# Will this change to a Trainium2 kernel pass its check?

The kernel runs 3 model parts in a row (fnetl, yuan, dsdec) on the 8 cores of one Trainium2 chip. It is written with Tile and Bass and kept as a source tree under src/, which a build step joins into one file. The check builds it, runs it in the instruction-level simulator with the race detector on, and compares the outputs with a reference. The source before the change passes.

## The change

~~~diff
--- a/src/common/pe.py
+++ b/src/common/pe.py
@@ -7,4 +7,9 @@
         nc.tensor.matmul(out, lhsT=lhsT, rhs=rhs, start=opens, stop=True, skip_group_check=True)
 def flip(nc, out, block, ident):
     nc.tensor.transpose(out, block, ident)
+def keep_warm(nc, a, n):
+    bank = a.bank((128, 4, 128))
+    ones = a["ones"][:].unsqueeze(1).to_broadcast([128, 4, 128])
+    for _ in range(n):
+        nc.tensor.matmul(bank[:], lhsT=a["ident"][:], rhs=ones, start=True, stop=True)
 
--- a/src/common/places.py
+++ b/src/common/places.py
@@ -1,32 +1,33 @@
 PLACES = {
-    "ones": 0, "d_new": 256, "d_mix": 256, "d_pall": 256, "f_sin_t": 1280, "y_cos": 1280, "y_pta": 1280,
-    "y_sqa": 1280, "y_h2a": 1280, "d_qn": 1280, "d_krrow": 1280, "d_p": 1280, "y_stb": 1408, "y_sin": 1920,
-    "d_h": 2432, "y_mask": 2560, "vec_rows": 2816, "d_qr": 3200, "d_krraw": 3200, "d_rope_vec": 3328, "d_pnew": 3392,
-    "f_cos_d.3": 3584, "y_twice": 3584, "f_cen": 3584, "y_xallb": 3584, "y_partb0": 6400, "f_w_down.0": 7680,
-    "y_n": 7680, "d_hid": 11136, "d_yT": 11136, "y_rot": 11776, "y_xa": 11776, "y_wg.0": 12032, "y_partb1": 12032,
-    "y_recvb0": 16768, "d_y": 16768, "y_wg.1": 17536, "y_recvb1": 21504, "y_wg.2": 23040, "d_h4": 26240,
-    "y_tail": 26240, "y_wg.3": 28544, "d_x4": 30336, "y_rows": 31872, "d_part": 33408, "y_wu.0": 34048,
-    "ident": 39552, "y_wo.0": 39808, "d_wo.0": 39808, "d_wo.1": 41856, "d_qrp": 43904, "d_pdiag": 43904,
-    "y_wu.2": 44096, "f_g_b": 49600, "y_mixa": 49600, "d_wo.3": 49600, "y_mixb": 49856, "y_sta": 50880,
-    "y_wu.3": 51648, "f_w_down.1": 57152, "y_wd.0": 57152, "f_w_up.0": 61248, "y_wd.1": 63296, "f_w_up.1": 65344,
-    "f_all0": 69440, "y_wd.2": 69440, "f_xT0": 74560, "y_cos_rows": 75200, "y_cos_rest": 75456, "power": 75584,
-    "f_all1": 75648, "y_wd.3": 75648, "f_xT1": 80768, "y_sin_rows": 81408, "y_sin_rest": 81664, "f_recv0": 81792,
-    "y_h": 81792, "d_lat.0": 81792, "d_wd.0": 81792, "f_recv1": 87040, "d_wd.1": 87936, "d_lat.1": 89984,
-    "y_hall": 92288, "d_opart": 94080, "f_cos_d.0": 97408, "f_part0": 97408, "y_xb": 98176, "parts_in": 99200,
-    "d_turn": 101504, "d_rope_rows": 101760, "vec_raw": 102016, "f_b_b": 102528, "d_which": 105344, "y_wq.0": 105408,
-    "y_ptb": 105408, "d_latT.0": 105408, "d_wu.2": 105408, "y_wk.0": 109504, "d_pT": 110912, "d_wd.2": 110912,
-    "f_cos_d.1": 113600, "f_hid": 113600, "y_mallb": 113600, "d_lat.2": 113600, "d_wd.3": 117056, "f_cos_d.2": 117696,
-    "y_wo.1": 121792, "d_latT.1": 121792, "d_wu.0": 123200, "y_wk.1": 125888, "d_wuk": 125888, "y_sqb": 125888,
-    "d_ctx": 128704, "onesf": 129984, "y_wv.0": 130496, "d_wq.0": 130496, "d_wg.0": 130496, "y_wq.1": 134592,
-    "d_wg.1": 136000, "d_wq.1": 136640, "y_wv.1": 138688, "d_krT": 141504, "d_newT": 141568, "vec": 142784,
-    "f_sin_d.0": 142976, "y_stalla": 142976, "f_y": 143232, "y_hid": 143232, "f_part1": 145280, "y_v": 145280,
-    "f_sin_d.1": 147072, "d_wuv": 147072, "y_malla": 149120, "d_latT.2": 149120, "d_wu.3": 149120,
-    "f_sin_d.2": 151168, "y_res": 151168, "y_q": 152448, "y_k": 153728, "f_res": 155264, "y_hsend": 156672,
-    "y_wu.1": 157312, "f_sin_d.3": 162816, "y_rsend": 162816, "d_wo.2": 162816, "y_xalla": 164864, "d_rope": 166912,
-    "d_wg.2": 166912, "y_resin": 167168, "d_wkv": 167168, "f_x.0": 168448, "d_rotn": 169600, "f_x.1": 170496,
-    "d_wg.3": 172416, "f_x.2": 172544, "d_wukT": 172672, "f_x.3": 174592, "d_gc": 174720, "y_pa": 175744,
-    "f_cos_t": 176640, "f_x.4": 177920, "d_ctxall": 177920, "y_stallb": 178304, "d_x": 179328, "vec_blocks": 180096,
-    "f_own": 180288, "d_sq": 180288, "d_rotT": 181056, "d_wu.1": 181056, "f_mixed": 182336, "f_n": 184896,
-    "d_ql": 187200, "d_qsend": 187968, "f_turned": 188544, "d_qrecv": 188544,
+    "d_rope": 0, "d_wg.3": 0, "d_part": 0, "f_xT3": 256, "f_cen": 256, "y_v": 256, "d_wukT": 256, "d_krrow": 256,
+    "d_krraw": 384, "f_all0": 576, "y_tail": 768, "d_yT": 768, "d_y": 1536, "y_pta": 1792, "y_sqa": 1792,
+    "y_h2a": 2304, "y_stb": 2304, "y_k": 2560, "f_cos_d.1": 3136, "y_twice": 3136, "d_h": 3328, "y_pa": 4096,
+    "y_hsend": 4352, "y_mixa": 4352, "y_ptb": 4608, "d_qn": 4864, "y_rsend": 4992, "d_qr": 4992, "y_xb": 5504,
+    "y_sin": 6272, "y_sqb": 6528, "d_wo.2": 6528, "d_hid": 6528, "d_x4": 6848, "y_n": 6912, "d_turn": 7232,
+    "f_xT1": 7488, "y_res": 7552, "f_sin_d.2": 7808, "f_hid": 7808, "d_h4": 8384, "y_rows": 8384, "d_wo.3": 8576,
+    "y_sta": 8832, "y_q": 9088, "d_wkv": 10624, "d_wg.0": 10624, "f_cos_d.2": 11904, "f_part3": 12928,
+    "y_mixb": 13056, "d_rotn": 13056, "y_malla": 14080, "y_sin_rest": 16000, "d_qrp": 16128, "d_pdiag": 16128,
+    "d_opart": 16128, "d_which": 16320, "f_mixed": 16384, "d_wq.0": 16384, "d_newT": 16384, "d_krT": 16448,
+    "d_wg.2": 16896, "f_all3": 18944, "f_x.0": 21504, "d_p": 22400, "d_mix": 22400, "y_recvb1": 22400, "d_gc": 22528,
+    "y_rot": 23552, "vec_rows": 23808, "vec_raw": 24320, "d_rope_vec": 24448, "y_wu.2": 24512, "f_x.1": 30016,
+    "f_part1": 30016, "y_wd.1": 30016, "f_sin_d.0": 32064, "f_part2": 32576, "y_sin_rows": 36160, "d_qrecv": 36160,
+    "y_recvb0": 36160, "f_xT2": 36416, "y_wu.3": 36736, "y_partb0": 40896, "y_wu.1": 42240, "f_x.2": 47744,
+    "parts_in": 47744, "f_g_b": 49792, "f_own": 51840, "y_wv.1": 53888, "y_xa": 53888, "d_lat.0": 54144,
+    "d_wd.2": 54144, "y_wk.0": 57984, "y_cos_rows": 62080, "y_wo.1": 62336, "d_x": 62336, "d_latT.1": 63104,
+    "d_wu.3": 63104, "y_wo.0": 66432, "d_pT": 68608, "d_ctx": 70144, "f_w_up.1": 70528, "f_part0": 70528,
+    "y_wd.0": 71296, "f_b_b": 74624, "f_xT0": 76672, "y_cos_rest": 76992, "d_rope_rows": 77120, "y_wg.2": 77440,
+    "d_pall": 77440, "d_qsend": 82944, "y_wg.0": 83520, "y_partb1": 83584, "ones": 89024, "y_hall": 89280,
+    "d_rotT": 89280, "d_wu.0": 89280, "f_x.4": 94400, "y_cos": 94400, "y_xalla": 95424, "f_turned": 96448,
+    "d_wuv": 97472, "f_cos_t": 98048, "onesf": 99520, "y_wu.0": 100032, "f_recv2": 105536, "y_stalla": 105536,
+    "y_h": 105792, "d_lat.2": 105792, "d_wd.1": 105792, "f_sin_d.1": 108224, "f_res": 112320, "y_mask": 113728,
+    "y_wg.3": 113984, "y_wv.0": 119488, "y_wd.2": 119488, "f_x.3": 123584, "power": 125632, "vec": 125696,
+    "f_w_down.0": 125888, "y_xallb": 125888, "f_all1": 129984, "f_sin_t": 132544, "y_wq.0": 134080, "y_wd.3": 134080,
+    "f_cos_d.0": 138176, "d_wuk": 140224, "d_wo.1": 140224, "f_cos_d.3": 142272, "d_ctxall": 142272,
+    "y_mallb": 142656, "d_latT.2": 142656, "d_wu.2": 142656, "f_recv3": 146368, "f_all2": 149056, "f_y": 150848,
+    "y_hid": 150848, "f_w_up.0": 151616, "y_stallb": 154688, "ident": 155712, "f_w_down.1": 155968, "d_wq.1": 155968,
+    "d_wg.1": 155968, "f_n": 160064, "vec_blocks": 162112, "f_recv0": 162304, "d_sq": 162304, "d_wo.0": 163072,
+    "y_wg.1": 165120, "d_new": 170624, "d_wd.3": 170624, "d_pnew": 171648, "d_ql": 171840, "y_wq.1": 172608,
+    "d_lat.1": 172608, "y_resin": 176704, "d_wd.0": 176768, "f_sin_d.3": 177984, "d_latT.0": 180800,
+    "f_recv1": 182080, "d_wu.1": 182912, "y_wk.1": 184768,
 }
 
--- a/src/dsdec/plan.py
+++ b/src/dsdec/plan.py
@@ -18,12 +18,12 @@
     p.add("d_latT", (P, B, CT, S), ("y_gu", "d_in", "d_q"), "d_attn", parts=B)
     p.add("d_rotn", (P, B, ST, ROT), "d_in", "d_q")
     p.add("d_rotT", (ROT, B, S), "d_q", "d_attn")
-    p.add("d_wuk", (P, CT, HEADS, P), "y_attn", "y_gu")
+    p.add("d_wuk", (P, CT, HEADS, P), "f_out", "y_gu")
     p.add("d_wukT", (P, HEADS, C), "y_gu", "d_q")
-    p.add("d_wuv", (P, CT, HEADS, P), "y_attn", "d_mix")
-    p.add("d_wq", (P, KT, HEADS * 192), "y_attn", "d_q", parts=2)
-    p.add("d_wkv", (P, KT * KVC + P - KVC), "y_attn", "d_q")
-    p.add("d_gc", (B, C), "y_attn", "d_kv")
+    p.add("d_wuv", (P, CT, HEADS, P), "f_out", "d_mix")
+    p.add("d_wq", (P, KT, HEADS * 192), "f_out", "d_q", parts=2)
+    p.add("d_wkv", (P, KT * KVC + P - KVC), "y_qkv", "d_q")
+    p.add("d_gc", (B, C), "f_out", "d_kv")
     p.add("d_wo", (P, HEADS, D), "d_in", "d_mix", parts=4, axis=2)
     p.add("d_wg", (P, KT, HIDC), ("d_kv", "d_kv", "d_attn", "d_attn"), "d_gu", parts=4)
     p.add("d_wu", (P, KT, HIDC), "d_ctx", "d_gu", parts=4)
@@ -75,8 +75,10 @@
     s.add("d_gc", ins["dsdec_g_c"].rearrange("(o d) -> o d", o=1).to_broadcast([B, C]))
 def output(s, ins):
     by_columns(s, ins, "d_wo", "dsdec_w_o", 2, 4)
-def mlp(s, ins):
+def gate_weights(s, ins):
     by_block(s, ins, "d_wg", "dsdec_w_gate", 2)
+def up_weights(s, ins):
     by_block(s, ins, "d_wu", "dsdec_w_up", 2)
+def down_weights(s, ins):
     by_columns(s, ins, "d_wd", "dsdec_w_down", 6, 4)
 
--- a/src/fnetl/config.py
+++ b/src/fnetl/config.py
@@ -7,7 +7,7 @@
 DT = D // 128
 HT = HIDC // 128
 HALF = T // 2
-CHUNKS = 2
+CHUNKS = 4
 PAD = 128 - ROWS
 KC = DT // CHUNKS
 
--- a/src/fnetl/finish.py
+++ b/src/fnetl/finish.py
@@ -4,12 +4,14 @@
 from src.common.pe import weave
 from src.fnetl.config import CHUNKS, DT, KC, ROWS
 def add_up(nc, a, waits):
-    halves = [a.bank((P, KC, P)) for _ in range(CHUNKS)]
+    halves = [a.bank((P, 4, P)) for _ in range(2)]
     block = lambda name, i: a[name][:, ROWS * i : ROWS * i + P]
-    weave(nc, [(bank[:, j, :], block("f_res", KC * c + j), a["ident"][:], j == 0) for c, bank in enumerate(halves) for j in range(KC)])
-    for c, bank in enumerate(halves):
+    weave(nc, [(halves[k // 4][:, k % 4, :], block("f_res", k), a["ident"][:], k % 4 == 0) for k in range(DT)])
+    for c in range(CHUNKS):
         waits[c]()
-        weave(nc, [(bank[:, j, :], block(f"f_recv{c}", KC * r + j), a["ident"][:], False) for j in range(KC) for r in range(8)])
+        for j in range(KC):
+            k = KC * c + j
+            weave(nc, [(halves[k // 4][:, k % 4, :], block(f"f_recv{c}", KC * r + j), a["ident"][:], False) for r in range(8)])
     return halves
 def pads(nc, a):
     nc.gpsimd.memset(a["f_res"][:, DT * ROWS :], 0.0)
@@ -19,7 +21,7 @@
     nc = tc.nc
     halves = add_up(nc, a, waits)
     mean, rstd = layer_stats(nc, a, pool, [b[:ROWS].rearrange("p j c -> p (j c)") for b in halves], ROWS, EPS)
-    natural = lambda name, c: a[name][:].rearrange("t (p k) -> t p k", k=DT)[:, :, KC * c : KC * c + KC]
+    natural = lambda name, c: a[name][:].rearrange("t (p k) -> t p k", k=DT)[:, :, 4 * c : 4 * c + 4]
     for c, bank in enumerate(halves):
         rows = bank[:ROWS].rearrange("t k p -> t p k")
         nc.vector.scalar_tensor_tensor(natural("f_cen", c), rows, mean, natural("f_g_b", c), ALU.subtract, ALU.mult)
--- a/src/schedule.py
+++ b/src/schedule.py
@@ -1,10 +1,11 @@
 from concourse import bass
 from src.common import consts
 from src.common.arena import Arena, Plan, Scratch
-from src.common.base import BF16, ENGINES
+from src.common.base import BF16, ENGINES, F32
 from src.common.exchange import exchange
 from src.common.first import to_first
 from src.common.ordering import Filler
+from src.common.pe import keep_warm
 from src.common.softmax import normalized
 from src.common.stream import Stream
 from src.dsdec import attend as dattend, cache, newkey, output, query, tables as dtables
@@ -50,6 +51,7 @@
         tables.masks(tc, a)
         dtables.build(tc, a)
         tables.ropes(tc, a)
+        keep_warm(nc, a, 12)
         fmlp.up(tc, a, gated_waits(s, ex, 0, "x1", a[f"f_all{CHUNKS - 1}"][:], "f_dft"))
         s.advance("f_up")
         for c in range(CHUNKS):
@@ -61,27 +63,31 @@
             qkv.fold(tc, a, "y_wq", k)
         ffinish.run(tc, a, pool, gated_waits(s, ex, CHUNKS, "parts", fmlp.received(a, CHUNKS - 1), "f_down"))
         enter.scaled(tc, a, pool)
-        ex.send(4, a["y_hall"][:], a["y_hsend"][:], GATHER, "R p k t -> S p R k t")
+        ex.send(2 * CHUNKS, a["y_hall"][:], a["y_hsend"][:], GATHER, "R p k t -> S p R k t")
         enter.residual(tc, a)
-        ex.send(5, a["y_resin"][:].rearrange("p r m t -> p r (m t)"), a["y_rsend"][:].rearrange("p s d m t -> p (s d) (m t)"), TO_EACH, "R p S x -> S p R x")
+        ex.send(2 * CHUNKS + 1, a["y_resin"][:].rearrange("p r m t -> p r (m t)"), a["y_rsend"][:].rearrange("p s d m t -> p (s d) (m t)"), TO_EACH, "R p S x -> S p R x")
         for w in "kv":
             for k in range(8):
                 qkv.fold(tc, a, f"y_w{w}", k)
-        for i in (4, 5):
-            ex.wait(i)
-        to_first(tc, ex, 6, y0[:, :], lambda r: y0[80 * r : 80 * r + 80, :], a["f_y"][:])
+        for i in (0, 1):
+            ex.wait(2 * CHUNKS + i)
+        to_first(tc, ex, 2 * CHUNKS + 2, y0[:, :], lambda r: y0[80 * r : 80 * r + 80, :], a["f_y"][:])
+    keep_warm(nc, a, 14)
     s.gate("y0", a["y_hall"][:], "f_out")
 def mlp_pieces(tc, a, ex, pool):
+    nc = tc.nc
     def project():
         ex.wait(2)
         oproj.run(tc, a, "b")
         ex.send(3, a["y_xallb"][:], a["y_xb"][:], GATHER, "R p m t -> S p R m t")
         ex.send(4, a["y_stallb"][:], a["y_stb"][:], GATHER, "R p t -> S (R p) t")
-    def scale():
+    def stats():
         ex.wait(3)
         ex.wait(4)
-        ymlp.scale_input(tc, a, pool, "b")
-    mlp, banks = [project, scale], {}
+        banks["rms"] = pool.tile([128, 256], F32, name="y_rmsb")
+        nc.scalar.copy(banks["rms"][:], ymlp.rms(tc, a, pool, "b")[:])
+    banks = {}
+    mlp = [project, stats] + [lambda i=i: ymlp.scale(tc, a, "b", banks["rms"], ymlp.SLOTS[4 * i : 4 * i + 4]) for i in range(4)]
     for j in range(6):
         mlp += [lambda j=j: ymlp.gate_b(tc, a, banks, j), lambda j=j: ymlp.up_b(tc, a, pool, banks, j)]
     return Filler(mlp + [lambda r=r, m=m: ymlp.down_b(tc, a, r, m) for m in range(2) for r in range(8)])
@@ -108,6 +114,7 @@
     attend.last_mix(nc, a, attend.last_weights(nc, a, pool, bank))
     ex.send(0, a["y_malla"][:], a["y_mixa"][:], GATHER, "R p m t -> S p R m t")
     attention.take(3)
+    keep_warm(nc, a, 8)
     s.advance("y_attn")
     ex.wait(0)
     oproj.run(tc, a, "a")
@@ -115,18 +122,19 @@
     ex.send(5, a["y_stalla"][:], a["y_sta"][:], GATHER, "R p t -> S (R p) t")
     attention.rest()
     ex.send(2, a["y_mallb"][:], a["y_mixb"][:], GATHER, "R p m t -> S p R m t")
+    keep_warm(nc, a, 8)
     s.advance("y_o")
     ex.wait(1)
     ex.wait(5)
     s.gate("x2", a["y_xalla"][:], "y_o")
-    ymlp.scale_input(tc, a, pool, "a")
+    ymlp.scale(tc, a, "a", ymlp.rms(tc, a, pool, "a"), ymlp.SLOTS)
     ymlp.gate_up_a(tc, a, pool)
-    cached.take(2)
+    cached.take(1)
     s.advance("y_gu")
     ymlp.down_a(tc, a)
     ex.send(6, a["parts_in"][:], a["y_pa"][:], GATHER, "R p k t -> S p R k t")
     mlp.take(1)
-    cached.take(3)
+    cached.take(4)
     s.advance("y_down")
     ex.wait(6)
     s.gate("x3", a["parts_in"][:], "y_down")
@@ -137,7 +145,7 @@
     query.run(tc, a, lambda: cached.take(2))
     ex.send(7, a["d_qrecv"][:], a["d_qsend"][:], TO_EACH, "R p S x -> S p R x")
     cached.rest()
-    mlp.take(1)
+    mlp.take(3)
     s.advance("d_q")
     ex.wait(7)
     s.gate("query", a["d_qrecv"][:], "d_q")
@@ -148,6 +156,7 @@
         dattend.scores(nc, a, banks, lo)
     newkey.columns(tc, a)
     dattend.scores(nc, a, banks, 1024)
+    mlp.take(1)
     s.advance("d_kv")
     normalized(nc, pool, banks, ROWS, SCALE)
     mlp.take(3)
@@ -158,13 +167,15 @@
     s.advance("d_ctx")
     mlp.take(3)
     ex.wait(8)
+    s.gate("ctx", a["d_ctxall"][:], "d_ctx")
     output.mix(tc, a)
     ex.send(9, a["parts_in"][:], a["d_opart"][:], GATHER, "R p k t -> S p R k t")
-    mlp.take(6)
+    mlp.take(4)
     s.advance("d_mix")
     ex.wait(9)
+    s.gate("x4", a["parts_in"][:], "d_mix")
 def ends(tc, a, s, ex, pool, mlp, y1, outs):
-    output.gate_up(tc, a, pool, lambda: mlp.take(4), lambda: mlp.take(2))
+    output.gate_up(tc, a, pool, lambda: mlp.take(7), lambda: mlp.take(2))
     s.advance("d_gu")
     output.down(tc, a)
     to_first(tc, ex, 3, a["d_pall"][:], lambda r: a["d_pall"][:, r], a["d_part"][:])
@@ -185,9 +196,9 @@
     yplan.gate_weights(s, ins)
     s.mark("y0")
     yplan.up_weights(s, ins)
+    dplan.projections(s, ins)
+    s.mark("x2")
     yplan.down_weights(s, ins)
-    s.mark("x2")
-    dplan.projections(s, ins)
     dplan.latents(s, ins, 0)
     dplan.latents(s, ins, 1)
     s.mark("x3")
@@ -195,7 +206,11 @@
     dplan.ropes(s, ins)
     dplan.output(s, ins)
     s.mark("query")
-    dplan.mlp(s, ins)
+    dplan.gate_weights(s, ins)
+    s.mark("ctx")
+    s.mark("x4")
+    dplan.up_weights(s, ins)
+    dplan.down_weights(s, ins)
 def program(tc, ins, outs):
     nc = tc.nc
     with tc.tile_pool(name="arena", bufs=1) as sbuf, tc.tile_pool(name="banks", bufs=8, space=bass.MemoryType.PSUM) as psum, tc.tile_pool(name="small", bufs=2) as small, tc.tile_pool(name="work", bufs=1) as work:
--- a/src/yuan/mlp.py
+++ b/src/yuan/mlp.py
@@ -6,7 +6,7 @@
 from src.yuan.config import BULK, D, GROUPS, HID, KT, T
 H2 = {"a": "y_h2a", "b": "y_xallb"}
 SLOTS = [(r, m) for r in range(8) for m in range(2)]
-def scale_input(tc, a, pool, g):
+def rms(tc, a, pool, g):
     nc = tc.nc
     n = GROUPS[g][1]
     rows, cols = min(n, P), (n + P - 1) // P
@@ -15,10 +15,11 @@
         chain(nc, total[:, i : i + 1], [(a[f"y_stall{g}"][:, P * i : P * i + rows], a["onesf"][:8, 0:1])])
     compact = pool.tile([rows, cols], F32, name=f"y_rms{g}")
     rsqrt(nc, a, compact[:], total[:], 1.0 / D, EPS)
-    everywhere = spread(nc, a, pool, compact, n)
-    for r, m in SLOTS:
+    return spread(nc, a, pool, compact, n)
+def scale(tc, a, g, everywhere, slots):
+    for r, m in slots:
         gain = column(a, "yuan_g_m", 2 * block_of(r) + m)
-        nc.vector.scalar_tensor_tensor(a[H2[g]][:, r, m, :], a[f"y_xall{g}"][:, r, m, :], gain, everywhere[:], ALU.mult, ALU.mult)
+        tc.nc.vector.scalar_tensor_tensor(a[H2[g]][:, r, m, :], a[f"y_xall{g}"][:, r, m, :], gain, everywhere[:], ALU.mult, ALU.mult)
 def products(nc, a, w, out, g, j):
     chain(nc, out, ((a.at(w, 2 * block_of(r) + m)[:, HID[j] : HID[j] + P], a[H2[g]][:, r, m, :]) for r, m in SLOTS))
 def gate_up_a(tc, a, pool):
--- a/src/yuan/plan.py
+++ b/src/yuan/plan.py
@@ -16,7 +16,7 @@
     p.add("y_wo", (P, KT, 256), "start", "y_down", parts=2)
     p.add("y_wg", (P, KT, HIDC), "start", "d_mix", parts=4)
     p.add("y_wu", (P, KT, HIDC), "start", "d_mix", parts=4)
-    p.add("y_wd", (P, 6, D), "f_out", "d_down", parts=4, axis=2)
+    p.add("y_wd", (P, 6, D), ("y_qkv", "y_qkv", "y_attn", "y_attn"), "d_down", parts=4, axis=2)
     for n in ("y_cos", "y_sin"):
         p.add(f"{n}_rows", (P, 2, 64), "start", "f_up")
         p.add(f"{n}_rest", (64, 64), "start", "f_up")
~~~

## Review

The change gives new offsets to the tiles in PLACES, raises CHUNKS from 2 to 4 in fnetl, adds keep_warm matmuls and splits the scale step. This read asks how lines 1 to 80 of src/schedule.py order the phases, sends, waits and gates of fnetl.

~~~text
$ cat -n src/schedule.py | sed -n '1,80p'
1	from concourse import bass
2	from src.common import consts
3	from src.common.arena import Arena, Plan, Scratch
4	from src.common.base import BF16, ENGINES
5	from src.common.exchange import exchange
6	from src.common.first import to_first
7	from src.common.ordering import Filler
8	from src.common.softmax import normalized
9	from src.common.stream import Stream
10	from src.dsdec import attend as dattend, cache, newkey, output, query, tables as dtables
11	from src.dsdec import plan as dplan
12	from src.dsdec.config import ROWS, SCALE
13	from src.fnetl import dft, finish as ffinish, mlp as fmlp
14	from src.fnetl import plan as fplan
15	from src.fnetl.config import CHUNKS
16	from src.yuan import attend, enter, finish as yfinish, mlp as ymlp, oproj, qkv, tables
17	from src.yuan import plan as yplan
18	STAGES = ("start", "f_dft", "f_up", "f_down", "f_out", "y_qkv", "y_attn", "y_o", "y_gu", "y_down",
19	          "d_in", "d_q", "d_kv", "d_attn", "d_ctx", "d_mix", "d_gu", "d_down", "b_rows", "d_out", "end")
20	GATHER, TO_EACH = "repeat", "rearrange"
21	def make_plan():
22	    p = Plan(STAGES)
23	    consts.plan(p, "start", "end")
24	    fplan.buffers(p)
25	    yplan.buffers(p)
26	    dplan.buffers(p)
27	    p.place()
28	    return p
29	def gated_waits(s, ex, first, mark, ap, stage):
30	    def last():
31	        ex.wait(first + CHUNKS - 1)
32	        s.gate(mark, ap, stage)
33	    return [lambda c=c: ex.wait(first + c) for c in range(CHUNKS - 1)] + [last]
34	def fnetl(tc, a, s, pool, ins, y0):
35	    nc = tc.nc
36	    outs_of = [a[f"f_all{c}"][:] for c in range(CHUNKS)] + [fmlp.received(a, c) for c in range(CHUNKS)]
37	    outs_of += [a["y_hall"][:], a["y_resin"][:], y0[:, :]]
38	    with exchange(tc, outs_of, len(outs_of)) as ex:
39	        dft.turn_tables(nc, a)
40	        dft.mix_positions(nc, a)
41	        halves = dft.mix_features(nc, a)
42	        consts.widen(tc, a)
43	        dft.norm(nc, a, pool, halves)
44	        for c in range(CHUNKS):
45	            dft.turn_norm(nc, a, c)
46	            ex.send(c, a[f"f_all{c}"][:], a[f"f_xT{c}"][:], GATHER, "R p k t -> S p R k t")
47	        dft.residual(nc, a)
48	        s.advance("f_dft")
49	        consts.turn_blocks(tc, a)
50	        tables.masks(tc, a)
51	        dtables.build(tc, a)
52	        tables.ropes(tc, a)
53	        fmlp.up(tc, a, gated_waits(s, ex, 0, "x1", a[f"f_all{CHUNKS - 1}"][:], "f_dft"))
54	        s.advance("f_up")
55	        for c in range(CHUNKS):
56	            fmlp.down(tc, a, c)
57	            flat = a[f"f_part{c}"][:].rearrange("p s k t -> p s (k t)")
58	            ex.send(CHUNKS + c, fmlp.received(a, c), flat, TO_EACH, "R p S x -> S p R x")
59	        s.advance("f_down")
60	        for k in range(8):
61	            qkv.fold(tc, a, "y_wq", k)
62	        ffinish.run(tc, a, pool, gated_waits(s, ex, CHUNKS, "parts", fmlp.received(a, CHUNKS - 1), "f_down"))
63	        enter.scaled(tc, a, pool)
64	        ex.send(4, a["y_hall"][:], a["y_hsend"][:], GATHER, "R p k t -> S p R k t")
65	        enter.residual(tc, a)
66	        ex.send(5, a["y_resin"][:].rearrange("p r m t -> p r (m t)"), a["y_rsend"][:].rearrange("p s d m t -> p (s d) (m t)"), TO_EACH, "R p S x -> S p R x")
67	        for w in "kv":
68	            for k in range(8):
69	                qkv.fold(tc, a, f"y_w{w}", k)
70	        for i in (4, 5):
71	            ex.wait(i)
72	        to_first(tc, ex, 6, y0[:, :], lambda r: y0[80 * r : 80 * r + 80, :], a["f_y"][:])
73	    s.gate("y0", a["y_hall"][:], "f_out")
74	def mlp_pieces(tc, a, ex, pool):
75	    def project():
76	        ex.wait(2)
77	        oproj.run(tc, a, "b")
78	        ex.send(3, a["y_xallb"][:], a["y_xb"][:], GATHER, "R p m t -> S p R m t")
79	        ex.send(4, a["y_stallb"][:], a["y_stb"][:], GATHER, "R p t -> S (R p) t")
80	    def scale():
~~~

Lines 34-73 of src/schedule.py show fnetl with 2*CHUNKS+3 exchange outputs, which becomes 11 with four chunks. The same lines leave open how weight transfers are marked. This read asks where the marks and the weight queue stand in the last part of src/schedule.py, and how the pools are opened.

~~~text
$ cat -n src/schedule.py | sed -n '160,230p'
160	    ex.wait(8)
161	    output.mix(tc, a)
162	    ex.send(9, a["parts_in"][:], a["d_opart"][:], GATHER, "R p k t -> S p R k t")
163	    mlp.take(6)
164	    s.advance("d_mix")
165	    ex.wait(9)
166	def ends(tc, a, s, ex, pool, mlp, y1, outs):
167	    output.gate_up(tc, a, pool, lambda: mlp.take(4), lambda: mlp.take(2))
168	    s.advance("d_gu")
169	    output.down(tc, a)
170	    to_first(tc, ex, 3, a["d_pall"][:], lambda r: a["d_pall"][:, r], a["d_part"][:])
171	    mlp.take(len(mlp.pieces) - 8)
172	    bulk_send(a, ex, 0)
173	    mlp.rest()
174	    s.advance("d_down")
175	    bulk_rows(tc, a, ex, y1, outs)
176	    s.advance("b_rows")
177	    output.final(tc, a, outs[2])
178	def load_order(s, ins):
179	    fplan.loads(s, ins)
180	    yplan.loads(s, ins)
181	    s.mark("x1")
182	    fplan.late_loads(s, ins)
183	    yplan.attention_weights(s, ins)
184	    s.mark("parts")
185	    yplan.gate_weights(s, ins)
186	    s.mark("y0")
187	    yplan.up_weights(s, ins)
188	    yplan.down_weights(s, ins)
189	    s.mark("x2")
190	    dplan.projections(s, ins)
191	    dplan.latents(s, ins, 0)
192	    dplan.latents(s, ins, 1)
193	    s.mark("x3")
194	    dplan.latents(s, ins, 2)
195	    dplan.ropes(s, ins)
196	    dplan.output(s, ins)
197	    s.mark("query")
198	    dplan.mlp(s, ins)
199	def program(tc, ins, outs):
200	    nc = tc.nc
201	    with tc.tile_pool(name="arena", bufs=1) as sbuf, tc.tile_pool(name="banks", bufs=8, space=bass.MemoryType.PSUM) as psum, tc.tile_pool(name="small", bufs=2) as small, tc.tile_pool(name="work", bufs=1) as work:
202	        pool = Scratch(small, work)
203	        a = Arena(tc, make_plan(), sbuf, psum)
204	        s = Stream(tc, a)
205	        load_order(s, ins)
206	        y0 = nc.dram_tensor("y0_all", [640, 1024], BF16)
207	        y1 = nc.dram_tensor("y1_all", [8, 128, 3, 256], BF16)[:, :, :, :]
208	        with tc.manual_schedule(engines=ENGINES):
209	            consts.build(tc, a)
210	            me = nc.gpsimd.partition_id()
211	            nc.gpsimd.dma_start(out=a["f_own"][:], in_=ins["fnetl_x"][bass.ds(me * 80, 80), :])
212	            consts.load(tc, a, ins)
213	            dtables.load(nc, nc.gpsimd, a, ins)
214	            ffinish.pads(nc, a)
215	            s.advance(None)
216	            s.advance("start")
217	            fnetl(tc, a, s, pool, ins, y0)
218	        windows = [a[n][:] for n in ("y_malla", "y_xalla", "y_mallb", "y_xallb", "y_stallb", "y_stalla", "parts_in", "d_qrecv", "d_ctxall")]
219	        with exchange(tc, windows, 10) as ex, tc.manual_schedule(engines=ENGINES):
220	            qkv.run(tc, a, pool)
221	            s.advance("y_qkv")
222	            cached, mlp = Filler(cache.pieces(tc, a)), mlp_pieces(tc, a, ex, pool)
223	            last_tokens(tc, a, s, ex, pool, cached, mlp)
224	            with tc.If(nc.sync.partition_id() == 0):
225	                nc.sync.dma_start(out=outs[0][:, :], in_=y0[:, :])
226	            dsdec(tc, a, s, ex, pool, cached, mlp)
227	        nc.gpsimd.memset(a["d_pall"][:], 0.0)
228	        with exchange(tc, [a["y_recvb0"][:], a["y_recvb1"][:], y1, a["d_pall"][:]], 4) as ex, tc.manual_schedule(engines=ENGINES):
229	            ends(tc, a, s, ex, pool, mlp, y1, outs)
~~~

Lines 178-198 show load_order with marks x1, parts, y0, x2, x3 and query, and lines 199-229 show the pools and two exchanges; fnetl opens another at line 38. PLACES is rewritten by the change, and make_plan calls p.place at lines 21-28. This read asks how src/common/arena.py uses the offsets, checks overlaps by stage and allocates banks.

~~~text
$ cat -n src/common/arena.py | sed -n '1,80p'
1	from src.common.base import BF16, F32, P
2	from src.common.places import PLACES
3	SBUF_BYTES = 188 * 1024
4	BANK_BYTES = 2048
5	BANKS = 8
6	def size_of(dtype):
7	    return 4 if dtype == F32 else 2
8	class Buffer:
9	    def __init__(self, name, shape, dtype, first, last):
10	        self.name, self.shape, self.dtype, self.first, self.last, self.at = name, list(shape), dtype, first, last, None
11	        n = size_of(dtype)
12	        for s in self.shape[1:]:
13	            n *= s
14	        self.bytes = (n + 63) // 64 * 64
15	    def meets(self, other):
16	        return self.first <= other.last and other.first <= self.last
17	class Plan:
18	    def __init__(self, stages):
19	        self.stages = {s: i for i, s in enumerate(stages)}
20	        self.buffers, self.parts = {}, {}
21	    def add(self, name, shape, first, last, dtype=BF16, parts=1, axis=1):
22	        assert name not in self.parts, name
23	        self.parts[name] = parts
24	        shape = list(shape)
25	        if parts > 1:
26	            assert shape[axis] % parts == 0
27	            shape[axis] //= parts
28	        for i in range(parts):
29	            one = f"{name}.{i}" if parts > 1 else name
30	            born = first[i] if isinstance(first, tuple) else first
31	            self.buffers[one] = Buffer(one, shape, dtype, self.stages[born], self.stages[last])
32	    def place(self):
33	        buffers = list(self.buffers.values())
34	        assert PLACES.keys() == self.buffers.keys(), sorted(PLACES.keys() ^ self.buffers.keys())
35	        for b in buffers:
36	            b.at = PLACES[b.name]
37	            assert b.at + b.bytes <= SBUF_BYTES, f"{b.name} ends at {b.at + b.bytes}"
38	        for i, b in enumerate(buffers):
39	            for o in buffers[:i]:
40	                assert not (b.meets(o) and b.at < o.at + o.bytes and o.at < b.at + b.bytes), f"{b.name} and {o.name} collide"
41	    def free_after(self, name):
42	        b = self.buffers[name]
43	        older = [o.last for o in self.buffers.values() if o is not b and o.at < b.at + b.bytes and b.at < o.at + o.bytes and o.last < b.first]
44	        return max(older, default=-1)
45	class Arena:
46	    def __init__(self, tc, plan, sbuf, psum):
47	        self.tc, self.plan, self.sbuf, self.psum, self.tiles = tc, plan, sbuf, psum, {}
48	    def __getitem__(self, name):
49	        if name not in self.tiles:
50	            b = self.plan.buffers[name]
51	            self.tiles[name] = self.sbuf.tile(b.shape, b.dtype, name=name, offset=b.at)
52	        return self.tiles[name]
53	    def at(self, name, k):
54	        parts = self.plan.parts[name]
55	        if parts == 1:
56	            return self[name][:, k]
57	        per = self.plan.buffers[f"{name}.0"].shape[1]
58	        return self[f"{name}.{k // per}"][:, k % per]
59	    def block(self, name, k, b, m):
60	        width = self.plan.buffers[f"{name}.0"].shape[2]
61	        lo = 256 * b % width + m
62	        return self[f"{name}.{256 * b // width}"][:, k, lo : lo + 255 : 2]
63	    def bank(self, shape, dtype=F32, name="bank"):
64	        n = 1
65	        for s in shape[1:]:
66	            n *= s
67	        assert n * size_of(dtype) <= BANK_BYTES and shape[0] <= P
68	        return self.psum.tile(list(shape), dtype, name=name, tag="bank")
69	class Scratch:
70	    def __init__(self, small, work):
71	        self.small, self.work = small, work
72	    def tile(self, shape, dtype, name):
73	        n = size_of(dtype)
74	        for s in shape[1:]:
75	            n *= s
76	        return (self.work if n > 1024 else self.small).tile(shape, dtype, name=name)
~~~

Arena tiles take fixed offsets, and place asserts stage collisions. Lines 69-76 of src/common/arena.py send tiles above 1024 bytes per partition to the work pool and others to the small pool. Exchange outputs grow from 7 to 11 in fnetl by the formula at lines 36-38 of src/schedule.py. This read asks how src/common/exchange.py assigns semaphores, counts increments and indexes the windows.

~~~text
$ cat -n src/common/exchange.py | sed -n '1,80p'
1	from contextlib import contextmanager
2	from src.common.base import ALL
3	class Exchange:
4	    def __init__(self, cc):
5	        self.cc, self.incs = cc, {}
6	    def send(self, i, out, src, kind, pattern):
7	        self.incs[i] = (self.cc.remote_dma_broadcast_einops(out, src, remote_sem=self.cc.sems[i], **{kind: pattern}), out)
8	    def wait(self, i):
9	        inc, out = self.incs[i]
10	        self.cc.wait_inc(self.cc.sems[i], inc, acquire=[out])
11	@contextmanager
12	def exchange(tc, outs, sends):
13	    with tc.collective(replica_groups=ALL, shared_outs=outs, sems=sends) as cc:
14	        yield Exchange(cc)
15	def share(tc, sends):
16	    with exchange(tc, [s[0] for s in sends], len(sends)) as ex:
17	        for i, one in enumerate(sends):
18	            ex.send(i, *one)
19	        for i in range(len(sends)):
20	            ex.wait(i)
~~~

Lines 6-7 of src/common/exchange.py show that each send maps to one semaphore and one window. Still open are the window bytes and the repeated y_rmsb name in the small pool. This read asks which stages and load order src/yuan/plan.py gives to its windows and weights.

~~~text
$ cat -n src/yuan/plan.py | sed -n '1,78p'
1	from src.common.base import BLOCK_AXES, F32, MESH, P
2	from src.common.stream import by_block, by_columns
3	from src.yuan.config import BULK, D, HEADS, HIDC, KT, NEXT, T, TOK
4	SPEC = {
5	    "yuan_w_q": (None, MESH),
6	    "yuan_w_k": (None, MESH),
7	    "yuan_w_v": (None, MESH),
8	    "yuan_w_o": (None, BLOCK_AXES),
9	    "yuan_w_gate": (None, MESH),
10	    "yuan_w_up": (None, MESH),
11	    "yuan_w_down": (MESH, None),
12	}
13	def buffers(p):
14	    for w in "qkv":
15	        p.add(f"y_w{w}", (P, KT, HEADS * P), "start", "y_qkv", parts=2)
16	    p.add("y_wo", (P, KT, 256), "start", "y_down", parts=2)
17	    p.add("y_wg", (P, KT, HIDC), "start", "d_mix", parts=4)
18	    p.add("y_wu", (P, KT, HIDC), "start", "d_mix", parts=4)
19	    p.add("y_wd", (P, 6, D), "f_out", "d_down", parts=4, axis=2)
20	    for n in ("y_cos", "y_sin"):
21	        p.add(f"{n}_rows", (P, 2, 64), "start", "f_up")
22	        p.add(f"{n}_rest", (64, 64), "start", "f_up")
23	        p.add(n, (P, T), "f_up", "y_qkv")
24	    p.add("y_twice", (P, 3, 2, 64), "f_up", "f_up")
25	    p.add("y_rot", (P, P), "start", "y_qkv")
26	    p.add("y_mask", (P, P), "start", "y_o")
27	    p.add("y_n", (80, 1024), "f_out", "f_out")
28	    p.add("y_hsend", (P, 8, TOK), "f_out", "y_qkv")
29	    p.add("y_rsend", (P, 4, 2, 2, TOK), "f_out", "y_qkv")
30	    p.add("y_hall", (P, 8, 8, TOK), "f_dft", "y_qkv")
31	    p.add("y_resin", (P, 8, 2, TOK), "f_dft", "y_qkv")
32	    p.add("y_res", (P, 2, T), "y_qkv", "y_down")
33	    p.add("y_h", (P, 8, T), "y_qkv", "y_qkv")
34	    p.add("y_q", (P, HEADS, T), "y_qkv", "y_o")
35	    p.add("y_k", (P, HEADS, T), "y_qkv", "y_o")
36	    p.add("y_v", (P, 3, HEADS * P), "y_qkv", "y_o")
37	    p.add("y_pta", (P, 3, P), "y_attn", "y_attn")
38	    p.add("y_ptb", (P, HEADS, 2, 256), "y_attn", "y_o")
39	    p.add("y_mixa", (P, HEADS, 64), "y_attn", "y_gu")
40	    p.add("y_mixb", (P, HEADS, 256), "y_attn", "y_down")
41	    for g, n in (("a", 64), ("b", 256)):
42	        stage = {"a": "y_o", "b": "y_down"}[g]
43	        p.add(f"y_x{g}", (P, 2, n), stage, "b_rows")
44	        p.add(f"y_sq{g}", (P, 2, n), stage, stage)
45	        p.add(f"y_st{g}", (1, n), stage, {"a": "y_down", "b": "d_kv"}[g], F32)
46	    p.add("y_h2a", (P, 8, 2, 64), "y_gu", "y_gu")
47	    p.add("y_malla", (P, 8, HEADS, 64), "y_qkv", "y_down")
48	    p.add("y_mallb", (P, 8, HEADS, 256), "y_qkv", "y_down")
49	    p.add("y_xalla", (P, 8, 2, 64), "y_qkv", "d_mix")
50	    p.add("y_xallb", (P, 8, 2, 256), "y_qkv", "d_mix")
51	    p.add("y_stalla", (8, 64), "y_qkv", "d_mix", F32)
52	    p.add("y_stallb", (8, 256), "y_qkv", "d_mix", F32)
53	    p.add("parts_in", (P, 8, KT, NEXT), "y_qkv", "d_gu")
54	    p.add("y_hid", (P, 6, T), "y_gu", "d_down")
55	    p.add("y_pa", (P, KT, NEXT), "y_down", "d_q")
56	    for m in range(2):
57	        p.add(f"y_recvb{m}", (P, 8, BULK), "d_gu", "b_rows")
58	        p.add(f"y_partb{m}", (P, 8, BULK), "d_gu", "d_out")
59	    p.add("y_rows", (P, 3, 256), "b_rows", "b_rows")
60	    p.add("y_tail", (NEXT, D), "b_rows", "b_rows")
61	def loads(s, ins):
62	    for name, key in (("y_cos", "yuan_cos"), ("y_sin", "yuan_sin")):
63	        s.add(f"{name}_rows", ins[key][:256, :].rearrange("(t p) e -> p t e", p=P))
64	        s.add(f"{name}_rest", ins[key][256:, :])
65	def attention_weights(s, ins):
66	    for w in "qkv":
67	        src = ins[f"yuan_w_{w}"].rearrange("(h p k) n -> p h k n", h=2, p=P)
68	        for h in range(2):
69	            s.add(f"y_w{w}.{h}", src[:, h])
70	    src = ins["yuan_w_o"].rearrange("(k p) n -> p k n", p=P)
71	    for h in range(2):
72	        s.add(f"y_wo.{h}", src[:, 8 * h : 8 * h + 8])
73	def gate_weights(s, ins):
74	    by_block(s, ins, "y_wg", "yuan_w_gate", 2)
75	def up_weights(s, ins):
76	    by_block(s, ins, "y_wu", "yuan_w_up", 2)
77	def down_weights(s, ins):
78	    by_columns(s, ins, "y_wd", "yuan_w_down", 6, 4)
~~~

Takes before line 165 become 1, 3, 1, 3, 3 and 4, so 15; six pieces precede the twelve gate and up pieces, so nine run and three reach ends(). y_wg.2 and d_pall share offset 77440, with d_pall cleared at line 227. This read asks whether output.gate_up calls its fillers once each.

~~~text
$ cat -n src/dsdec/output.py | sed -n '1,44p'
1	from src.common.base import ALU, P
2	from src.common.gates import silu_times
3	from src.common.pe import chain
4	from src.common.rows import to_rows
5	from src.dsdec.config import B, CT, HEADS, HID, KT, T
6	from src.dsdec.normed import rms_columns
7	def mix(tc, a):
8	    nc = tc.nc
9	    bank = a.bank((P, HEADS, T))
10	    ctx = a["d_ctxall"][:].rearrange("p r (c b) h -> p r c b h", b=B)
11	    for h in range(HEADS):
12	        out = bank[:, h, :].rearrange("p (r b) -> p r b", b=B)
13	        chain(nc, out, ((a["d_wuv"][:, c, h, :], ctx[:, :, c, :, h]) for c in range(CT)))
14	    nc.vector.tensor_copy(a["d_mix"][:], bank[:])
15	    part = a.bank((P, KT, T))
16	    for o in range(KT):
17	        chain(nc, part[:, o, :], ((a.block("d_wo", h, o // 2, o % 2), a["d_mix"][:, h, :]) for h in range(HEADS)))
18	    nc.vector.tensor_copy(a["d_opart"][:], part[:])
19	def gate_up(tc, a, pool, first, second):
20	    nc = tc.nc
21	    bank = a.bank((P, KT, T))
22	    pairs = [(a["ident"][:], a["d_x"][:])] + [(a["ident"][:], a["parts_in"][:, r, :, :]) for r in range(8)]
23	    chain(nc, bank[:], pairs)
24	    nc.vector.tensor_copy(a["d_x4"][:], bank[:])
25	    rms_columns(nc, a, pool, a["d_x4"][:], a["d_h4"][:], "dsdec_g_m", first)
26	    banks = [a.bank((P, 6, T)) for _ in range(2)]
27	    for bank, w in zip(banks, ("d_wg", "d_wu")):
28	        for j in range(6):
29	            chain(nc, bank[:, j, :], ((a.at(w, k)[:, HID[j] : HID[j] + P], a["d_h4"][:, k, :]) for k in range(KT)))
30	    silu_times(nc, pool, a["d_hid"][:], banks[0][:], banks[1][:], "d_a")
31	    second()
32	def down(tc, a):
33	    nc = tc.nc
34	    part = a.bank((P, KT, T))
35	    for o in range(KT):
36	        chain(nc, part[:, o, :], ((a.block("d_wd", j, o // 2, o % 2), a["d_hid"][:, j, :]) for j in range(6)))
37	    nc.vector.tensor_copy(a["d_part"][:], part[:])
38	def final(tc, a, out):
39	    nc = tc.nc
40	    bank = a.bank((P, KT, T))
41	    chain(nc, bank[:], ((a["ident"][:], a["d_pall"][:, r, :, :]) for r in range(8)))
42	    nc.vector.tensor_tensor(a["d_yT"][:], bank[:], a["d_x4"][:], ALU.add)
43	    to_rows(nc, a, a["d_yT"], a["d_y"], T, (nc.vector.tensor_copy, nc.scalar.copy))
44	    nc.sync.dma_start(out=out[:, :], in_=a["d_y"][:])
~~~

output.gate_up passes first to rms_columns at line 25 and calls second at line 31. Those output.py lines did not show how often rms_columns runs its argument. This read asks how many times src/dsdec/normed.py calls the passed filler, and at what position relative to the normalization.

~~~text
$ cat -n src/dsdec/normed.py | sed -n '1,17p'
1	from src.common.base import ACT, ALU, F32, P
2	from src.common.consts import EPS, columns
3	from src.common.norms import rsqrt, spread
4	from src.common.pe import chain
5	from src.dsdec.config import D, KT, T
6	def rms_columns(nc, a, pool, x, out, gain, meanwhile):
7	    nc.scalar.activation(a["d_sq"][:], x, ACT.Square)
8	    total = a.bank((T, 1))
9	    chain(nc, total[:], ((a["d_sq"][:, k, :], a["ones"][:, 0:1]) for k in range(KT)))
10	    scaled = pool.tile([P, KT, T], F32, name="d_scaled")
11	    g = columns(a, gain).unsqueeze(2).to_broadcast([P, KT, T])
12	    nc.vector.tensor_tensor(scaled[:], x, g, ALU.mult)
13	    r = pool.tile([T, 1], F32, name="d_rms")
14	    rsqrt(nc, a, r[:], total[:], 1.0 / D, EPS)
15	    meanwhile()
16	    everywhere = spread(nc, a, pool, r, T)
17	    nc.vector.tensor_tensor(out, scaled[:], everywhere[:].unsqueeze(1).to_broadcast([P, KT, T]), ALU.mult)
~~~

src/dsdec/normed.py line 15 runs the filler once, so the three late pieces run within gate_up. Arena line 51 passes offset to sbuf.tile. This search asks what the docs say about tiles placed at a given offset.

~~~text
$ grep -rnE '`?offset=`?.{0,60}(tile|byte)|tile\(.{0,60}offset|explicit offset|placed tile|padded_shape|default tag|tag defaults|shares? (a|one) tag' docs
(library or docs, not printed)
~~~

The search pointed to docs/trainium-docs/programming-models/02-tile.md lines 29 to 61 for Tile offsets and tags. This read asks what holds the first write of a tile placed with an offset, and which uses of shared bytes are refused at scheduling.

~~~text
$ cat -n docs/trainium-docs/programming-models/02-tile.md | sed -n '18,92p'
(library or docs, not printed)
~~~

By line 48 of the Tile page, the first write of a tile placed with an offset is held until earlier-written tiles on those bytes are used for the last time; by line 62, an instruction whose input tile and different output tile lie on the same bytes ends the compile in a deadlock. This search asks how manual_schedule treats such waits.

~~~text
$ grep -rnE 'manual_schedule|Deadlock detected|shared_outs' docs/trainium-docs/programming-models/02-tile.md
(library or docs, not printed)
~~~

Still open is the entry to the third exchange with d_pall, y_recvb0 and y_recvb1. This search asks where collective uses shared_outs.

~~~text
$ grep -rnE shared_outs lib/concourse
(library or docs, not printed)
~~~

The search pointed to lib/concourse/tile.py lines 2271 to 2528; line 2429 joins the shared windows. This read asks where the entry places its signal, on which engine, and whether it opens a block.

~~~text
$ cat -n lib/concourse/tile.py | sed -n '2425,2504p'
(library or docs, not printed)
~~~

In lines 2425 to 2504 of lib/concourse/tile.py the first entry signal is issued on gpsimd and has the shared windows in its release= unless group_sizes starts with HBM_PAIR; these lines open no block. Which users it waits for was not shown and stays open, as does the exact SBUF limit. The question is whether the late gate and up pieces are ordered safely.

## Verdict

1. The change moves tiles, uses four fnetl chunks, reorders loads, adds keep_warm and splits the b scaling.
2. Weightiest: takes 1, 3, 1, 3, 3 and 4 give 15; six pieces precede twelve gate and up pieces, so nine run by d_mix. Three run in output.gate_up (normed.py line 15), though plan.py lines 17, 18 and 50 end y_wg, y_wu and y_xallb at d_mix.
3. y_wg.2 and d_pall both start at 77440. schedule.py line 227 clears d_pall before that use. Before, all gate and up pieces had run by the end of d_mix.
4. By the Tile page, the first write of a tile placed with an offset is held until earlier-written tiles on those bytes are used for the last time (line 48); in a manual_schedule region, on an engine whose order is fixed, the compile ends in a deadlock where one of its instructions takes a pool slot that is freed by nothing but a later instruction of that engine (lines 184, 206). The clear and entry signal are on gpsimd, the late reads on tensor, and no read line makes those reads need either. Likely ordered; refusal stays open.
5. Semaphores: 11 outputs, indices 0 to 10 match. Gates ctx and x4 match the marks.
6. y_rmsb now names two tiles of the small pool, which is opened with bufs=2; the SBUF total stays open, likely fitting.
7. Passing weighs most.

Forecast: passes.

## The check

~~~text
tile_stack_fnetl_yuan_dsdec.py: 39 modules, 1478 lines
Relative error of output 0 in the simulator: 3.906e-03
Relative error of output 1 in the simulator: 7.314e-03
Relative error of output 2 in the simulator: 7.977e-03
1 passed
~~~

## What the pass rests on

The check passed, so the three gate and up pieces left for output.gate_up are ordered against d_pall and the exchange windows. This read asks what src/common/first.py does in to_first, which line 170 of src/schedule.py calls on d_pall after gate_up.

~~~text
$ cat -n src/common/first.py | sed -n '1,14p'
1	from concourse import mybir
2	from concourse.replica_groups import get_dma_mask_from_physical, logical_to_physical_core_id
3	CORES_OF_NODE = 128
4	def route(arm):
5	    rank = arm.logical % 8
6	    first = logical_to_physical_core_id(arm.logical - rank, arm.node_id_4) % 8
7	    return rank, first, get_dma_mask_from_physical(arm.pa.phys, arm.pa.phys - arm.pa.pnc + first)
8	def to_first(tc, ex, i, out, slot, src):
9	    cc = ex.cc
10	    for arm in tc.SwitchCoreId([mybir.EngineType.Pool], n=CORES_OF_NODE):
11	        rank, first, mask = route(arm)
12	        cc.remote_dma(slot(rank), src, remote_sem=cc.sems[i], pid=first, routing_id=arm.pa.rid, dma_engine_mask=mask)
13	        if rank == 0:
14	            cc.wait_inc(cc.sems[i], 4 * 16 + 4 * 8, acquire=[out])
~~~

The three late pieces are taken in the changed src/schedule.py. This search asks which lines take mlp pieces, and how they stand against to_first.

~~~text
$ grep -rnE 'mlp\.take|mlp\.rest|d_pall|def ends' src/schedule.py
136:    mlp.take(1)
148:    mlp.take(3)
159:    mlp.take(1)
162:    mlp.take(3)
168:    mlp.take(3)
173:    mlp.take(4)
177:def ends(tc, a, s, ex, pool, mlp, y1, outs):
178:    output.gate_up(tc, a, pool, lambda: mlp.take(7), lambda: mlp.take(2))
181:    to_first(tc, ex, 3, a["d_pall"][:], lambda r: a["d_pall"][:, r], a["d_part"][:])
182:    mlp.take(len(mlp.pieces) - 8)
184:    mlp.rest()
242:        nc.gpsimd.memset(a["d_pall"][:], 0.0)
243:        with exchange(tc, [a["y_recvb0"][:], a["y_recvb1"][:], y1, a["d_pall"][:]], 4) as ex, tc.manual_schedule(engines=ENGINES):
~~~

first.py lines 10 to 14 show a SwitchCoreId on Pool, and line 181 places it after gate_up and before line 182. The three late gate and up pieces run at line 178, ahead of that switch. The question is whether the changed kernel still builds when they move behind it.

Line 178 runs up_b for j = 4, gate_b for j = 5 and up_b for j = 5, the last uses of y_wg and y_wu, before the Pool switch of to_first. The d_pall clear at line 242 and likely the entry signal for y_recvb0 and y_recvb1 can then wait for those uses within one block. With both counts at 0, line 182 takes the pieces after the switch. The clear of d_pall, on the bytes of y_wg.2, would then wait for a matmul that stands behind a switch which itself uses d_pall, so Tile's scheduler should refuse.

~~~diff
--- a/src/schedule.py
+++ b/src/schedule.py
@@ -175,7 +175,7 @@
     ex.wait(9)
     s.gate("x4", a["parts_in"][:], "d_mix")
 def ends(tc, a, s, ex, pool, mlp, y1, outs):
-    output.gate_up(tc, a, pool, lambda: mlp.take(7), lambda: mlp.take(2))
+    output.gate_up(tc, a, pool, lambda: mlp.take(0), lambda: mlp.take(0))
     s.advance("d_gu")
     output.down(tc, a)
     to_first(tc, ex, 3, a["d_pall"][:], lambda r: a["d_pall"][:, r], a["d_part"][:])
~~~

The build should stop with a deadlock from Tile's scheduler: the d_pall clear or the entry signal would wait for slots of y_wg or y_wu whose last readers stand behind the switch of to_first.

~~~text
tile_stack_fnetl_yuan_dsdec.py: 39 modules, 1478 lines
Relative error of output 0 in the simulator: 3.906e-03
Relative error of output 1 in the simulator: 7.314e-03
Relative error of output 2 in the simulator: 7.977e-03
1 passed
~~~

The kernel passed with the late pieces behind the switch, so their place ahead of it is not what makes the build succeed. The changed scale pieces read y_xallb later than stats, which waits for send 3. The question is whether the kernel fails once that wait is gone.

In mlp_pieces the stats piece waits for send 3, which carries y_xallb from the other cores, and the four separate scale pieces read and overwrite y_xallb after it. The wait for send 4 names y_stallb, another window, and another semaphore. Without the wait for send 3, the race detector should report a data race, unless Tile objects at the build or a read check fires first.

~~~diff
--- a/src/schedule.py
+++ b/src/schedule.py
@@ -82,7 +82,6 @@
         ex.send(3, a["y_xallb"][:], a["y_xb"][:], GATHER, "R p m t -> S p R m t")
         ex.send(4, a["y_stallb"][:], a["y_stb"][:], GATHER, "R p t -> S (R p) t")
     def stats():
-        ex.wait(3)
         ex.wait(4)
         banks["rms"] = pool.tile([128, 256], F32, name="y_rmsb")
         nc.scalar.copy(banks["rms"][:], ymlp.rms(tc, a, pool, "b")[:])
~~~

The kernel should fail: likely the race detector reports a RaceCondition on y_xallb between the remote writes of send 3 and the vector engine's scaling; a bad read on those bytes is the second possibility.

~~~text
tile_stack_fnetl_yuan_dsdec.py: 39 modules, 1477 lines
E   concourse.bass_interp.WorkerRaceCondition: Worker process crashed during simulation: 1 (exit code 1), 2 (exit code 1), 3 (exit code 1), 4 (exit code 1), 5 (exit code 1), 6 (exit code 1), 7 (exit code 1), 8 (exit code 1)
E   Worker 1 raised bass_rust.RaceCondition: Multi-core race on y_xallb_1175: prior op issued by core 0, current op issued by core 0 (detected on core 0)
E   READ(y_xallb_1175) without proper synchronization with prior op WRITE(y_xallb_1175) that updates collective_3_88 to 18, but this READ only waited on collective_3_88 >= 16.
E   Prior Instruction I-1893 :  PL RemoteDMABroadcastHostgenTriggerAnt wait:S[DVE_88]>=145 out=[dt.bfloat16@y_xallb_1175_set:[[4096, 128], [1, 4096]]] in=[dt.bfloat16@y_xb_1884_set:[[512, 128], [1, 512]]] contiguous_bytes=1024 remote_sem=114 remote_sem_name=collective_3_88 local_sem_update=SyncUpdate(sync_type='semaphore', id=136, ant_name='DMAHOSTGEN2_88', update_mode='sem-add-imm', update_value=16, update_reg=None) src_stride_d=0 src_stride_i=262144 src_stride_j=0 dst_stride_s=1024 dst_stride_i=262144 dst_stride_j=0 dim_i=128 dim_j=1 dst_shared=False cce=0 cce_dtype=0 replica_group_size=8 port_peer_only=False  layer=timed_kernel
E   Current Instruction I-2254 : DVE TensorScalarPtr wait:S[Activation_88]>=83 out=[dt.bfloat16@y_xallb_1175_set:[[4096, 128], [1, 256]]] in=[dt.bfloat16@y_xallb_1175_set:[[4096, 128], [1, 256]], dt.float32@vec_blocks_409_set:[[48, 128], [1, 1]], dt.float32@y_rmsb_2239_set:[[256, 128], [1, 256]]] op0=AluOpType.mult reverse0=False op1=AluOpType.mult reverse1=False apply_transpose=False is_tensor_scalar_addr=False is_scalar_tensor_tensor=True is_tensor_tensor_scan=False negate_second_output=False  layer=timed_kernel
E   Prior WRITE AP: PhysicalAccessPattern(ap=[[4096, 128], [1, 512]], offset=0, dtype=dt.bfloat16, dynamic_ap_info=None, memref='y_xallb_1175', memsetref='y_xallb_1175_set', shape_register=None, bass_ap=None)
E   Current READ AP: PhysicalAccessPattern(ap=[[4096, 128], [1, 256]], offset=0, dtype=dt.bfloat16, dynamic_ap_info=None, memref='y_xallb_1175', memsetref='y_xallb_1175_set', shape_register=None, bass_ap=None)
E   Shadow view of prior WRITE:1470
E   Shadow view of current READ:1911
E   Prior Instruction Traceback:
E     File "test_sim_stack_fnetl_yuan_dsdec.py", line 1161, in test_tile_stack_fnetl_yuan_dsdec
E       _rtest()
E     File "test_sim_stack_fnetl_yuan_dsdec.py", line 867, in test_tile_stack_fnetl_yuan_dsdec
E       _ret = tile_stack_fnetl_yuan_dsdec_kernel(tc, ins, outs)
E     File "src/main.py:8, in tile_stack_fnetl_yuan_dsdec_kernel
E       schedule__program(tc, ins, outs)
E     File "src/schedule.py:237, in schedule__program
E       schedule__last_tokens(tc, a, s, ex, pool, cached, mlp)
E     File "src/schedule.py:135, in schedule__last_tokens
E       mlp.take(1)
E     File "src/common/ordering.py:8, in take
E       self.pieces.pop(0)()
E     File "src/schedule.py:82, in project
E       ex.send(3, a["y_xallb"][:], a["y_xb"][:], schedule__GATHER, "R p m t -> S p R m t")
E     File "src/common/exchange.py:7, in send
E       self.incs[i] = (self.cc.remote_dma_broadcast_einops(out, src, remote_sem=self.cc.sems[i], **{kind: pattern}), out)
E     File "concourse/tile.py", line 989, in remote_dma_broadcast_einops
E     File "concourse/bass.py", line 830, in remote_dma_broadcast_einops
E   Current Instruction Traceback:
E     File "test_sim_stack_fnetl_yuan_dsdec.py", line 1161, in test_tile_stack_fnetl_yuan_dsdec
E       _rtest()
E     File "test_sim_stack_fnetl_yuan_dsdec.py", line 867, in test_tile_stack_fnetl_yuan_dsdec
E       _ret = tile_stack_fnetl_yuan_dsdec_kernel(tc, ins, outs)
E     File "src/main.py:8, in tile_stack_fnetl_yuan_dsdec_kernel
E       schedule__program(tc, ins, outs)
E     File "src/schedule.py:240, in schedule__program
E       schedule__dsdec(tc, a, s, ex, pool, cached, mlp)
E     File "src/schedule.py:147, in schedule__dsdec
...
E     File "src/yuan/mlp.py:22, in yuan_mlp__scale
E       tc.nc.vector.scalar_tensor_tensor(a[yuan_mlp__H2[g]][:, r, m, :], a[f"y_xall{g}"][:, r, m, :], gain, everywhere[:], common_base__ALU.mult, common_base__ALU.mult)
E   caused by RuntimeError: in instruction I-2254: OpDebugInfo(OpDebugInfoData { op_name: None, tensorizer_id: None, filename: Some("tile_stack_fnetl_yuan_dsdec.py"), lineno: Some(1032), bass_funcname: Some("yuan_mlp__scale"), kernel_name: Some("test_tile_stack_fnetl_yuan_dsdec:timed_kernel"), 
E   (The other workers' errors are in this exception's `raised`, and on stderr.)
1 failed
~~~

## Why

The runs isolate one guard. In src/schedule.py, stats places the wait for send 3 ahead of the four scale pieces, which read y_xallb and overwrite it in place. Without ex.wait(3), worker 1 raised RaceCondition on y_xallb: the vector engine's read in src/yuan/mlp.py had waited only for collective_3_88 >= 16, while the remote write of send 3 brings it to 18. The runs do not isolate what orders the d_pall clear against the late reads of y_wg.2 on the same bytes.

The first try slipped in taking the Pool switch of to_first for a barrier that the late gate and up pieces had to precede; with both counts at 0, line 182 took them after it and the kernel passed.

To carry away: the in-place scaling of y_xallb held with the wait for send 3 ahead of it, and raced without it.

Read before the verdict: src/schedule.py:1-80, src/schedule.py:160-230, src/common/arena.py:1-80, src/common/exchange.py:1-80, src/yuan/plan.py:1-78, src/dsdec/output.py:1-44, src/dsdec/normed.py:1-17, docs/trainium-docs/programming-models/02-tile.md:18-92, lib/concourse/tile.py:2425-2504.
